# Will this change to a Trainium2 kernel pass its check?

The kernel runs 3 model parts in a row (falcon, hunyuan, whisper) on the 8 cores of one Trainium2 chip. It is written with Tile and Bass and kept as a source tree under src/, which a build step joins into one file. The check builds it, runs it in the instruction-level simulator with the race detector on, and compares the outputs with a reference. The source before the change passes.

## The change

~~~diff
--- a/src/common/consts.py
+++ b/src/common/consts.py
@@ -1,5 +1,8 @@
 from src.common.types import ALU, BF, F32
 NEG = -1.0e30
+ONES = 1.0019378662109375
+def fill(engine, tile, value):
+    engine.memset(tile.bitcast(F32), ONES if value else 0.0)
 class Consts:
     def __init__(self, env, span):
         nc = env.nc
--- a/src/falcon/alibi.py
+++ b/src/falcon/alibi.py
@@ -1,9 +1,7 @@
+from src.common.consts import fill
 from src.common.order import behind
 from src.common.types import ACTF, BF, F32
 from src.falcon.config import E, HEADS, K_AUG, T, V_W
-ONES = 1.0019378662109375
-def fill(engine, tile, value):
-    engine.memset(tile.bitcast(F32), ONES if value else 0.0)
 def constant_rows(env, plan):
     fill(env.nc.vector, plan.k[E:K_AUG, :, :], 0)
     fill(env.nc.vector, plan.k[E:E + 2, :, :], 1)
--- a/src/hunyuan/cross.py
+++ b/src/hunyuan/cross.py
@@ -25,10 +25,10 @@
             if half:
                 env.stream.done(names[k])
         head_norm(env, qn[:, 8 * half:8 * half + 8, :], [dense.ps[n][:] for n in (2 * half, 2 * half + 1)], 4, E, EPS, span.sub(3328), "h_cq")
-    for half in range(2):
-        env.fill(2.5)
+    def turn(half):
         h = slice(8 * half, 8 * half + 8)
         turn_all(env, q_t[:, h, :], qn[:, h, :].rearrange("p h e -> p (h e)"), OWN, E, 8, turn_banks[half:half + 1], scale=gain)
+    return turn
 class Attend:
     def __init__(self, env, q_t, k_all, v_all, mix, span):
         self.env, self.q_t, self.k_all, self.v_all, self.mix = env, q_t, k_all, v_all, mix
--- a/src/hunyuan/stages.py
+++ b/src/hunyuan/stages.py
@@ -4,6 +4,7 @@
 from src.common.norms import inv_sqrt, norm_turn, normalize
 from src.common.order import merge, run
 from src.common.owners import BLOCKS, MORE, NEXT, rows_in_order
+from src.common.consts import fill
 from src.common.turn import turn_all
 from src.common.types import ALU, BF, F32
 from src.common.vectors import Columns, row, rows_of
@@ -63,15 +64,18 @@
                 yield lambda: ex.gather(mine[:], "R p k t -> S p k R t")
         norm_turn(env, mine, x, EPS, self.mod[1], self.mod[0], temp, "h_n1", (0, 1), 6.0, opened)
         env.stream.hold(self.h[:])
+    def make_room(self):
+        env, span = self.env, self.map.qkv.again()
+        self.q, self.k = (env.tile(n, [128, MINE, T], BF, span) for n in ("h_q", "h_k"))
+        self.v = env.tile("h_v", [128, TILES, MINE, V_W], BF, span)
+        self.mix_at = span
+        fill(env.nc.gpsimd, self.q[64:128, :, :], 0)
+        fill(env.nc.gpsimd, self.k[64:128, :, :], 0)
+        fill(env.nc.gpsimd, self.k[M_ROW:M_ROW + 2, :, :], 1)
+        env.nc.gpsimd.memset(self.v[:, :, :, E:V_W], 1.0)
     def projections(self, between):
-        env, nc, span = self.env, self.env.nc, self.map.qkv.again()
-        q, k = (env.tile(n, [128, MINE, T], BF, span) for n in ("h_q", "h_k"))
-        v = env.tile("h_v", [128, TILES, MINE, V_W], BF, span)
-        self.mix = env.tile("h_mix", [OWN, 8, MINE, E], BF, span)
-        nc.gpsimd.memset(q[64:128, :, :], 0.0)
-        nc.gpsimd.memset(k[64:128, :, :], 0.0)
-        nc.gpsimd.memset(k[M_ROW:M_ROW + 2, :, :], 1.0)
-        nc.gpsimd.memset(v[:, :, :, E:V_W], 1.0)
+        env, q, k, v = self.env, self.q, self.k, self.v
+        self.mix = env.tile("h_mix", [OWN, 8, MINE, E], BF, self.mix_at)
         project = qkv.Project(env, self.h, self.rows[0], (self.gain["qn"], self.gain["kn"]), q, k, v, self.map.exps)
         ps = project.multiply(0, (0, 1, 2, 3), 4)
         for pair in range(qkv.PAIRS):
@@ -98,10 +102,11 @@
                 run(att.pending)
                 ex.all_to_all(att.rows[:, :, head, :])
         run(att.row_max(0, (0, 2)))
-        env.fill(1.5)
+        second = att.row_max(1, (0,))
+        for _ in range(3):
+            next(second)
         att.max_rows(0, 6)
-        env.fill(1.0)
-        merge(att.head(0, (2,), (4, 5)), att.row_max(1, (0,)), 1)
+        merge(att.head(0, (2,), (4, 5)), second)
         att.max_rows(1, 6)
         close(0)
         run(att.head(1, (0, 2), (4, 5)))
@@ -135,14 +140,16 @@
         nc.gpsimd.memset(q_t[64:128, :, :], 0.0)
         mix = env.tile("h_cmix", [OWN, HEADS, E], BF, span)
         self.stats = env.tile("h_n3_st", [OWN, 3, 6], F32, span)
-        temp = span.sub(15 * 1024)
         for i, (k0, count) in enumerate(((0, 4), (4, 4), (8, 3))):
             env.filler.warm(1.0)
             turn_all(env, x_t[:, k0:k0 + count, :], self.xb[:, 128 * k0:], OWN, 128, count, (4 + i % 2,))
-        cross.queries(env, x_t, b_cq, self.gain["cqn"], q_t, temp.again(), (0, 1, 2, 3), (4, 5))
-        att = cross.Attend(env, q_t, self.k_all, self.v_all, mix, temp.again())
+        turn = cross.queries(env, x_t, b_cq, self.gain["cqn"], q_t, span, (0, 1, 2, 3), (4, 5))
+        att = cross.Attend(env, q_t, self.k_all, self.v_all, mix, self.map.attend.again())
         flat, done = mix[:].rearrange("p h e -> p (h e)"), 0
+        turn(0)
         att.scores(0, 0)
+        env.fill(2.0)
+        turn(1)
         for g in range(HEADS // 4):
             if g + 1 < HEADS // 4:
                 att.scores(g + 1, 2 * ((g + 1) % 2))
--- a/src/sbuf_map.py
+++ b/src/sbuf_map.py
@@ -29,6 +29,7 @@
         self.tail = at(work.end - 12288, 12288, "rows and first norm")
         self.cross = at(p0, 3 * quarter, "cross attention")
         assert self.b_down.end <= self.tail.start
+        self.attend = at(p0 + 13024, 3 * quarter - 13024, "weights of the cross attention, behind its queries")
         self.audio = at(w, SMALL + HALL - 2560, "cross keys and values")
         self.audio_w = at(w + SMALL + HALL, 8192, "w_ck"), at(work.end - 8192, 8192, "w_cv")
         self.frames_t = self.audio.end, self.qkv.start + 11008
--- a/src/schedule.py
+++ b/src/schedule.py
@@ -38,6 +38,7 @@
         env.filler.finish()
         hunyuan.send_before()
     falcon.up({1: send_before, 3: lambda: hunyuan.modulation(6)})
+    hunyuan.make_room()
     falcon.down_first(sbuf_map.hand.again())
     whisper.fetch_vectors()
     hunyuan.attention_input(falcon.y[0:OWN, 0:D])
~~~

## Review

The diff adds self.attend at p0 + 13024 and places h_q, h_k and h_v through map.qkv earlier, before falcon.down_first. Where do p0, quarter, qkv, exps, audio, audio_w and hand lie in src/sbuf_map.py, and which of these ranges overlap?

~~~text
$ cat -n src/sbuf_map.py | sed -n '1,70p'
1	from src.common.arena import Span
2	from src.falcon.ffn import RECVS, SENDS, SLOT
3	TOTAL = 212736
4	CONST, RING, HAND, KEEP = 2560, 57 * 1024, 5632, 27 * 1024
5	SMALL, ATT = 10 * 1024, 25088
6	HALL = 16896
7	X1 = 8192
8	class SbufMap:
9	    def __init__(self):
10	        span = Span(0, TOTAL, "sbuf")
11	        self.const, self.ring = span.sub(CONST, "constants"), span.sub(RING, "ring")
12	        self.hand = span.sub(HAND, "hand-over")
13	        self.keep = span.sub(KEEP, "kept")
14	        self.work = work = span.sub(span.left, "work")
15	        w, rest = work.start, work.start + SMALL + ATT
16	        assert ATT == HALL + X1
17	        def at(start, size, name):
18	            assert start + size <= work.end, name
19	            return Span(start, size, name)
20	        self.hall = at(w + SMALL, HALL, "h of all tokens")
21	        self.late_x = at(rest, 16384, "x1, xb and rows")
22	        p0 = rest + 16384
23	        quarter = (SENDS + RECVS) * SLOT // 4
24	        self.exps = at(p0, quarter, "P of head 0"), at(p0 + 2 * quarter, quarter, "P of head 1")
25	        self.pads = at(p0 + quarter, quarter, "self attention")
26	        self.mem = at(p0 + 3 * quarter, quarter, "audio frames")
27	        self.qkv = at(p0 + 4 * quarter, 14592, "q, k, v and mix")
28	        self.b_down = at(self.qkv.end, 3072, "row of w_down")
29	        self.tail = at(work.end - 12288, 12288, "rows and first norm")
30	        self.cross = at(p0, 3 * quarter, "cross attention")
31	        assert self.b_down.end <= self.tail.start
32	        self.audio = at(w, SMALL + HALL - 2560, "cross keys and values")
33	        self.audio_w = at(w + SMALL + HALL, 8192, "w_ck"), at(work.end - 8192, 8192, "w_cv")
34	        self.frames_t = self.audio.end, self.qkv.start + 11008
35	        self.next = at(p0, 10752, "rows for the next layer")
36	        self.more = at(p0 + 10752, HALL, "the other rows, gathered")
37	        self.more_hid = at(self.audio.end, 2560 + 8192, "hidden of the other rows")
38	        self.small3 = at(self.keep.start + 1024, 8192 + 5760, "third layer's small tiles")
39	        self.rows3 = at(self.mem.start, quarter, "third layer's rows")
40	        self.temp3 = self.tail
~~~

The map shows h_q, h_k, h_v and h_mix in 14592 bytes at p0 + 4 * quarter, exps and cross from p0, and frames_t naming qkv.start + 11008, inside that region. Hazards so far: early h_v against frames_t, early fills against Falcon tiles, and attend against the query tiles. From the hunks of src/hunyuan/stages.py: who uses these ranges, and in which order?

~~~text
$ cat -n src/hunyuan/stages.py | sed -n '28,107p'
28	        self.vec = (Columns(env, "h_gain", [(n, ins[f"hunyuan_g_{n}"], E) for n in ("qn", "kn", "cqn", "ckn")], self.small),
29	                    Columns(env, "h_bup", [("b", ins["hunyuan_b_up"], 128)], self.small))
30	        env.stream.side(w_mod, self.keep.start)
31	    def before(self, temp, banks):
32	        env, keep = self.env, self.keep
33	        span = temp.sub(6 * 1024)
34	        temp = temp.sub(temp.left)
35	        self.k_all = env.tile("h_k_all", [128, 8, MINE, MEM], BF, keep)
36	        self.v_all = env.tile("h_v_all", [128, 8, 2, MINE, V_W], BF, keep)
37	        g = self.vec[0].turn(self.small, banks[0])
38	        for n in g:
39	            env.nc.vector.tensor_scalar_mul(g[n], g[n], ROOT * (SCALE if "q" in n else 1.0))
40	        self.gain = {n: v[0:E, :] for n, v in g.items()}
41	        self.b_up = self.vec[1].turn(self.small, banks[1])["b"]
42	        yield 0.1
43	        silu = modulate.condition(env, self.cond[0], span, banks[0])
44	        self.finish_kv = yield from cross_kv.run(env, *self.text, self.gain["ckn"], self.k_all, self.v_all, temp, banks)
45	        every = yield from modulate.compute(env, silu, self.cond[1], span, banks)
46	        self.mod_at = every, keep.sub(keep.left), span
47	    def send_before(self):
48	        every, span, temp = self.mod_at
49	        raw, self.gates = modulate.fetch(self.env, every, span, temp)
50	        self.finish_kv()
51	        self.mod_at = raw, span
52	    def modulation(self, bank):
53	        self.mod = modulate.columns(self.env, *self.mod_at, bank)
54	    def attention_input(self, x):
55	        env, ins, temp = self.env, self.env.ins, self.map.tail.again()
56	        self.x = x
57	        self.rows = rows_of(env, "h_bqkv", [ins[f"hunyuan_b_{n}"] for n in "qkv"], temp), row(env, "h_bo", ins["hunyuan_b_o"], temp)
58	        mine = env.tile("h_ht", [128, KD, OWN], BF, temp)
59	        self.h = env.tile("h_hall", [128, KD, T], BF, self.map.hall.start)
60	        @contextmanager
61	        def opened():
62	            with env.exchange.open(self.h[:].rearrange("p k (r t) -> p k r t", t=OWN)) as ex:
63	                yield lambda: ex.gather(mine[:], "R p k t -> S p k R t")
64	        norm_turn(env, mine, x, EPS, self.mod[1], self.mod[0], temp, "h_n1", (0, 1), 6.0, opened)
65	        env.stream.hold(self.h[:])
66	    def projections(self, between):
67	        env, nc, span = self.env, self.env.nc, self.map.qkv.again()
68	        q, k = (env.tile(n, [128, MINE, T], BF, span) for n in ("h_q", "h_k"))
69	        v = env.tile("h_v", [128, TILES, MINE, V_W], BF, span)
70	        self.mix = env.tile("h_mix", [OWN, 8, MINE, E], BF, span)
71	        nc.gpsimd.memset(q[64:128, :, :], 0.0)
72	        nc.gpsimd.memset(k[64:128, :, :], 0.0)
73	        nc.gpsimd.memset(k[M_ROW:M_ROW + 2, :, :], 1.0)
74	        nc.gpsimd.memset(v[:, :, :, E:V_W], 1.0)
75	        project = qkv.Project(env, self.h, self.rows[0], (self.gain["qn"], self.gain["kn"]), q, k, v, self.map.exps)
76	        ps = project.multiply(0, (0, 1, 2, 3), 4)
77	        for pair in range(qkv.PAIRS):
78	            n = project.norm(pair, ps)
79	            if pair + 1 < qkv.PAIRS:
80	                ps = project.multiply(pair + 1, (0, 1, 2, 3), 4)
81	            else:
82	                env.stream.done("h_wqkv")
83	                env.fill(3.0)
84	            if pair == 0:
85	                between()
86	            else:
87	                env.fill(2.0)
88	            project.turn(pair, n, (5, 6))
89	        self.att = SelfAttention(env, q, k, v, self.map.pads.again(), self.map.exps)
90	    def attention(self, whisper):
91	        env, nc, att, mix, span = self.env, self.env.nc, self.att, self.mix, self.map.late_x.again()
92	        self.x1, self.xb_at = env.tile("h_x1", [OWN, D], F32, span), span.take(D * 2)
93	        self.xb = env.tile("h_xb", [OWN, D], BF, self.xb_at)
94	        b_cq, b_co = (row(env, f"h_b{n}", env.ins[f"hunyuan_b_{n}"], span) for n in ("cq", "co"))
95	        self.late_rows = b_cq, b_co, row(env, "h_bdown", env.ins["hunyuan_b_down"], self.map.b_down.again())
96	        def close(head):
97	            with env.exchange.open(mix[:, :, head, :]) as ex:
98	                run(att.pending)
99	                ex.all_to_all(att.rows[:, :, head, :])
100	        run(att.row_max(0, (0, 2)))
101	        env.fill(1.5)
102	        att.max_rows(0, 6)
103	        env.fill(1.0)
104	        merge(att.head(0, (2,), (4, 5)), att.row_max(1, (0,)), 1)
105	        att.max_rows(1, 6)
106	        close(0)
107	        run(att.head(1, (0, 2), (4, 5)))
~~~

The map lines gave the placements but not the users. The last hunk of src/hunyuan/stages.py places the Attend tiles at map.attend. What does the span of the cross attention hold before the queries, and what is read after the queries?

~~~text
$ cat -n src/hunyuan/stages.py | sed -n '108,180p'
108	        env.fill(0.5)
109	        close(1)
110	        env.filler.finish()
111	        flat, mix_t = mix[:].rearrange("p r h e -> p (r h e)"), env.tile("h_mixt", [128, KD, OWN], BF, self.map.exps[1].start)
112	        temp = env.tile("h_gated", [OWN, D], F32, self.map.exps[0].start)
113	        env.filler.warm(4.5)
114	        for i, (k0, count) in enumerate(((0, 4), (4, 4), (8, 3))):
115	            turn_all(env, mix_t[:, k0:k0 + count, :], flat[:, 128 * k0:], OWN, 128, count, (4 + i % 2,))
116	        def take(n, ps):
117	            at, width = BLOCKS3[n]
118	            c = slice(at, at + width)
119	            nc.vector.tensor_tensor(temp[:, c], ps, self.gates[0][:, c], ALU.mult)
120	            nc.vector.tensor_tensor(self.xb[:, c], temp[:, c], self.x[:, c], ALU.add)
121	            nc.gpsimd.tensor_tensor(self.x1[:, c], temp[:, c], self.x[:, c], ALU.add)
122	        names = [f"h_wo{k}" for k in range(KD)]
123	        cross.output(env, mix_t, lambda k: env.stream.take(names[k])[:, 0, :], self.rows[1], names, take, (0, 1, 2), f"h_wcq{KD - 1}")
124	        whisper.make_room()
125	        whisper.fetch()
126	        env.stream.pump()
127	        env.filler.add(whisper.before((6, 7)))
128	    def cross_attention(self):
129	        env, nc = self.env, self.env.nc
130	        span = self.map.cross.again()
131	        env.stream.side(self.w_up0, self.map.qkv.start)
132	        b_cq, b_co, self.b_down = self.late_rows
133	        x_t, mix_t = (env.tile(n, [128, KD, OWN], BF, span) for n in ("h_xt", "h_mixt"))
134	        q_t = env.tile("h_cq", [128, HEADS, OWN], BF, span)
135	        nc.gpsimd.memset(q_t[64:128, :, :], 0.0)
136	        mix = env.tile("h_cmix", [OWN, HEADS, E], BF, span)
137	        self.stats = env.tile("h_n3_st", [OWN, 3, 6], F32, span)
138	        temp = span.sub(15 * 1024)
139	        for i, (k0, count) in enumerate(((0, 4), (4, 4), (8, 3))):
140	            env.filler.warm(1.0)
141	            turn_all(env, x_t[:, k0:k0 + count, :], self.xb[:, 128 * k0:], OWN, 128, count, (4 + i % 2,))
142	        cross.queries(env, x_t, b_cq, self.gain["cqn"], q_t, temp.again(), (0, 1, 2, 3), (4, 5))
143	        att = cross.Attend(env, q_t, self.k_all, self.v_all, mix, temp.again())
144	        flat, done = mix[:].rearrange("p h e -> p (h e)"), 0
145	        att.scores(0, 0)
146	        for g in range(HEADS // 4):
147	            if g + 1 < HEADS // 4:
148	                att.scores(g + 1, 2 * ((g + 1) % 2))
149	            env.fill(1.5)
150	            att.sums(g, 4, 5)
151	            upto = (g + 1) * N4 // 128
152	            turn_all(env, mix_t[:, done:upto, :], flat[:, 128 * done:], OWN, 128, upto - done, (4,))
153	            done = upto
154	        def take(n, ps):
155	            at, width = BLOCKS3[n]
156	            c = slice(at, at + width)
157	            nc.vector.tensor_tensor(self.x1[:, c], ps, self.x1[:, c], ALU.add)
158	            nc.vector.bn_stats(self.stats[:, n, :], self.x1[:, c])
159	        names = [f"h_wco{k}" for k in range(KD)]
160	        cross.output(env, mix_t, lambda k: env.stream.take(names[k])[:, 0, :], b_co, names, take, (0, 1, 2))
161	    def norm3(self):
162	        env, nc, span = self.env, self.env.nc, Span(self.map.qkv.start + 8448, 6144)
163	        temp = Span(self.map.cross.start + 12288, 6144)
164	        self.next_t = env.tile("h_next_t", [128, KD, NEXT], BF, span)
165	        self.more_t = env.tile("h_more_t", [128, KD, MORE], BF, span)
166	        self.x_more = env.tile("h_x_more", [MORE, D], F32, self.map.late_x.start + D * 6)
167	        mv, inv = env.tile("h_n3_mv", [OWN, 2], F32, temp), env.tile("h_n3_inv", [OWN, 1], F32, temp)
168	        xn = env.tile("h_n3_xn", [OWN, D], BF, temp)
169	        nc.vector.bn_aggr(mv[:], self.stats[:])
170	        inv_sqrt(env, inv[:], mv[:, 1:2], EPS, temp, "h_n3")
171	        normalize(env, xn[:], self.x1[:], mv[:, 0:1], inv[:])
172	        env.fill(5.0)
173	        parts = [env.bank("h_n3_ps", [128, 6, OWN], BF, b) for b in (4, 5)]
174	        for k in range(KD):
175	            nc.tensor.transpose(parts[k // 6][:, k % 6, :], xn[:, 128 * k:128 * k + 128], env.consts.ident[0:OWN, 0:OWN])
176	        def modulate_part(dst, t0, n):
177	            for k in range(KD):
178	                c = slice(k, k + 1)
179	                env.evac.affine(dst[:, k, :], parts[k // 6][:, k % 6, t0:t0 + n], self.mod[4][:, c], self.mod[3][:, c])
180	        self.part = Part(env, "h_next", NEXT, self.x1, self.gates[1])
~~~

In lines 130 to 138 x_t, mix_t, q_t, mix and the statistics take the cross span, then temp takes 15360 bytes; line 131 sends w_up0 to qkv.start and line 127 runs whisper.before as filler. The diff drops temp and puts the queries at the running span. Which sizes and names do queries and Attend in src/hunyuan/cross.py take, and who reads qn last?

~~~text
$ cat -n src/hunyuan/cross.py | sed -n '1,80p'
1	from src.common.norms import head_norm
2	from src.common.order import run
3	from src.common.softmax import weigh
4	from src.common.turn import turn_all
5	from src.common.types import ACTF, ALU, AX, BF, F32
6	from src.common.vectors import add_row
7	from src.hunyuan.config import BLOCKS3, D, E, EPS, HEADS, KD, MEM, N4, OWN, V_W
8	class Dense:
9	    def __init__(self, env, weight, bias, blocks, banks):
10	        self.env, self.weight, self.blocks = env, weight, blocks
11	        self.ps = [env.bank("h_y_ps", [OWN, width], F32, b) for b, (_, width) in zip(banks, blocks)]
12	        for ps, (at, width) in zip(self.ps, blocks):
13	            add_row(env, ps[:], bias[:, at:at + width], OWN)
14	    def add(self, n, k, lhs, stop):
15	        at, width = self.blocks[n]
16	        self.env.nc.tensor.matmul(self.ps[n][:], lhs, self.weight(k)[:, at:at + width], start=False, stop=stop)
17	def queries(env, x_t, bias, gain, q_t, span, banks, turn_banks):
18	    names = [f"h_wcq{k}" for k in range(KD)]
19	    dense = Dense(env, lambda k: env.stream.take(names[k])[:, 0, :], bias, [(N4 * n, N4) for n in range(4)], banks)
20	    qn = env.tile("h_cqn", [OWN, HEADS, E], BF, span)
21	    for half in range(2):
22	        for k in range(KD):
23	            for n in (2 * half, 2 * half + 1):
24	                dense.add(n, k, x_t[:, k, :], k == KD - 1)
25	            if half:
26	                env.stream.done(names[k])
27	        head_norm(env, qn[:, 8 * half:8 * half + 8, :], [dense.ps[n][:] for n in (2 * half, 2 * half + 1)], 4, E, EPS, span.sub(3328), "h_cq")
28	    for half in range(2):
29	        env.fill(2.5)
30	        h = slice(8 * half, 8 * half + 8)
31	        turn_all(env, q_t[:, h, :], qn[:, h, :].rearrange("p h e -> p (h e)"), OWN, E, 8, turn_banks[half:half + 1], scale=gain)
32	class Attend:
33	    def __init__(self, env, q_t, k_all, v_all, mix, span):
34	        self.env, self.q_t, self.k_all, self.v_all, self.mix = env, q_t, k_all, v_all, mix
35	        self.low, self.inv = (env.tile(n, [OWN, HEADS], F32, span) for n in ("h_clow", "h_cinv"))
36	        self.p = env.tile("h_cp", [OWN, HEADS, MEM], BF, span)
37	        self.p_t = env.tile("h_cpt", [128, HEADS, 2, OWN], BF, span)
38	    def scores(self, g, bank):
39	        env, nc = self.env, self.env.nc
40	        ps = env.bank("h_cs_ps", [OWN, 4, MEM], F32, bank)
41	        for i in range(4):
42	            h = 4 * g + i
43	            nc.tensor.matmul(ps[:, i, :], self.q_t[:, h, :], self.k_all[:, h // 2, h % 2, :], start=True, stop=True)
44	        nc.vector.tensor_reduce(self.low[:, 4 * g:4 * g + 4], ps[:], AX.X, ALU.max, negate=True)
45	        for i in range(4):
46	            h = 4 * g + i
47	            nc.scalar.activation(self.p[:, h, :], ps[:, i, :], ACTF.Exp, bias=self.low[:, h:h + 1])
48	    def sums(self, g, turn_bank, out_bank):
49	        env, h = self.env, slice(4 * g, 4 * g + 4)
50	        turn_all(env, self.p_t[:, h, :, :].rearrange("p h j t -> p (h j) t"), self.p[:, h, :].rearrange("p h r -> p (h r)"), OWN, 128, 8, [turn_bank])
51	        run(weigh(env, lambda h: [((j, h), self.p_t[:, h, j, :]) for j in range(2)],
52	                  lambda jh: self.v_all[:, jh[1] // 2, jh[0], jh[1] % 2, 0:E + 1], h, E, self.mix[:, h, :], self.inv[:, h], out_bank))
53	def output(env, mix_t, weight, bias, names, take, banks, last=None):
54	    dense = Dense(env, weight, bias, BLOCKS3, banks)
55	    early = KD - 3
56	    for k in range(early):
57	        for n in range(3):
58	            dense.add(n, k, mix_t[:, k, :], False)
59	        env.stream.done(names[k], last=last)
60	    for n in range(3):
61	        for k in range(early, KD):
62	            dense.add(n, k, mix_t[:, k, :], k == KD - 1)
63	        take(n, dense.ps[n][:])
64	    env.stream.done(*names[early:], last=last)
65	    assert HEADS * E == D
~~~

Attend takes h_clow, h_cinv, h_cp and h_cpt; queries takes h_cqn, then a sub span of 3328 bytes per half; with the diff the second turn of h_cqn follows scores(0), which writes h_clow and h_cp. What are OWN, T, MINE, V_W, E, D, MEM, M_ROW, SLOT, SENDS and RECVS?

~~~text
$ grep -rnE '(^|[ ,])(OWN|T|MINE|V_W|MEM|M_ROW|TILES|E|HEADS|KD|SLOT|SENDS|RECVS|D|K_AUG)(, [A-Z_0-9]+)* = ' src
src/hunyuan/config.py:2:T, D, HID = 768, 1408, 6144
src/hunyuan/config.py:3:OWN, TILES = OWN2, 6
src/hunyuan/config.py:4:HEADS, E = 16, 88
src/hunyuan/config.py:5:MINE = 2
src/hunyuan/config.py:6:KD, MH = D // 128, HID // 8 // 128
src/hunyuan/config.py:7:MEM, MEM_D = 256, 1024
src/hunyuan/config.py:15:M_ROW = 96
src/hunyuan/config.py:16:V_W = E + 2
src/whisper/config.py:1:T, D, HID = 96, 1280, 5120
src/whisper/config.py:2:HEADS, E = 5, 64
src/whisper/config.py:4:KD, MH = D // 128, HID // 8 // 128
src/whisper/config.py:5:MEM = 1536
src/whisper/config.py:12:M_ROW = E
src/whisper/config.py:13:V_W = E + 2
src/falcon/config.py:1:T, D, HID = 1024, 2048, 8192
src/falcon/config.py:2:HEADS, E = 4, 64
src/falcon/config.py:4:TILES = T // 128
src/falcon/config.py:5:KD = D // 128
src/falcon/config.py:8:K_AUG = 128
src/falcon/config.py:9:V_W = E + 2
src/falcon/ffn.py:8:SLOT, SENDS, RECVS = 3 * OWN2 * 8 * 2, 4, 4
~~~

The Attend and queries lines gave names and shapes but not the constants. Where is frames_t used, and where do the users of map.audio, audio_w, hand, mem and exps lie?

~~~text
$ grep -rnE 'frames_t|audio_w|map\.(audio|hand|mem|exps|pads|qkv|next|more|tail|cross)|def (take|sub|again|make_room|down_first)|self\.(start|end|size) =' src
src/hunyuan/stages.py:55:        env, ins, temp = self.env, self.env.ins, self.map.tail.again()
src/hunyuan/stages.py:67:        env, nc, span = self.env, self.env.nc, self.map.qkv.again()
src/hunyuan/stages.py:75:        project = qkv.Project(env, self.h, self.rows[0], (self.gain["qn"], self.gain["kn"]), q, k, v, self.map.exps)
src/hunyuan/stages.py:89:        self.att = SelfAttention(env, q, k, v, self.map.pads.again(), self.map.exps)
src/hunyuan/stages.py:111:        flat, mix_t = mix[:].rearrange("p r h e -> p (r h e)"), env.tile("h_mixt", [128, KD, OWN], BF, self.map.exps[1].start)
src/hunyuan/stages.py:112:        temp = env.tile("h_gated", [OWN, D], F32, self.map.exps[0].start)
src/hunyuan/stages.py:116:        def take(n, ps):
src/hunyuan/stages.py:130:        span = self.map.cross.again()
src/hunyuan/stages.py:131:        env.stream.side(self.w_up0, self.map.qkv.start)
src/hunyuan/stages.py:154:        def take(n, ps):
src/hunyuan/stages.py:162:        env, nc, span = self.env, self.env.nc, Span(self.map.qkv.start + 8448, 6144)
src/hunyuan/stages.py:163:        temp = Span(self.map.cross.start + 12288, 6144)
src/hunyuan/stages.py:181:        with self.part.opened(self.map.next.again()) as send:
src/hunyuan/stages.py:187:        env, part, span = self.env, self.part, self.map.next.again()
src/hunyuan/stages.py:189:        part.y = self.y_next = env.tile("h_y_next", [NEXT, D], BF, self.map.hand.start)
src/hunyuan/stages.py:200:        with self.more.opened(self.map.more.again()) as send:
src/hunyuan/stages.py:202:        return self.feed_more(self.map.more_hid.again())
src/hunyuan/stages.py:206:        yield from self.more.down(self.late_rows[2], CHUNKS, self.map.next.again(), span, (6, 7), (6, 7), "late")
src/sbuf_map.py:33:        self.audio_w = at(w + SMALL + HALL, 8192, "w_ck"), at(work.end - 8192, 8192, "w_cv")
src/sbuf_map.py:34:        self.frames_t = self.audio.end, self.qkv.start + 11008
src/whisper/stages.py:10:    def make_room(self):
src/whisper/stages.py:12:        self.keep = self.map.audio.again()
src/whisper/stages.py:16:        env, ins, temp = self.env, self.env.ins, Span(self.map.hand.start + 4096, 1536)
src/whisper/stages.py:23:        for load, span in zip(plan.loads_before(self.env.ins), self.map.audio_w):
src/whisper/stages.py:25:        mem = self.map.mem.start
src/whisper/stages.py:36:        yield from cross_kv.run(env, self.mems, self.b_cv, b_ck[:], self.k_t, self.v, self.mem_at, self.map.frames_t, banks)
src/schedule.py:41:    falcon.down_first(sbuf_map.hand.again())
src/schedule.py:51:    x_at = sbuf_map.hand.start + D * 2
src/common/arena.py:10:    def take(self, size):
src/common/arena.py:15:    def sub(self, size, name=None):
src/common/arena.py:17:    def again(self):
src/common/arena.py:19:    def again_from(self):
src/common/stream.py:23:        self.env, self.start, self.end = env, span.start, span.end
src/common/stream.py:59:    def take(self, name):
src/falcon/stages.py:136:    def down_first(self, hand_over):
src/falcon/norm2.py:12:    def take(self, n, ps):
~~~

With T 768, OWN 96, SLOT 4608 and quarter 9216, h_q and h_k take 3072 bytes each and h_v 2160; frames_t starts at 11008, clear of these. The searches did not show how a span moves or who held the region before. Which stages surround the new make_room in src/schedule.py, and which spans do they receive?

~~~text
$ cat -n src/schedule.py | sed -n '1,80p'
1	from src.common.arena import Arena
2	from src.common.consts import Consts
3	from src.common.env import Env
4	from src.common.evac import Evac
5	from src.common.exchange import Exchange
6	from src.common.order import Fill
7	from src.common.pipeline import Pipeline
8	from src.common.stream import Stream
9	from src.common.types import BF, ENG
10	from src.falcon import plan as falcon_plan
11	from src.falcon.stages import Falcon
12	from src.hunyuan import plan as hunyuan_plan
13	from src.hunyuan.config import D, OWN
14	from src.hunyuan.stages import Hunyuan
15	from src.sbuf_map import SbufMap
16	from src.whisper import plan as whisper_plan
17	from src.whisper.config import D as WD, T as WT
18	from src.whisper.stages import Whisper
19	def run(tc, ins, outs):
20	    pools = tc.sbuf_pool(name="sbuf", bufs=1), tc.psum_pool(name="psum", bufs=1)
21	    with pools[0] as sbuf, pools[1] as psum, tc.manual_schedule(engines={ENG.SP, ENG.PE, ENG.Pool}):
22	        env, sbuf_map = Env(tc, ins, outs, Arena(sbuf, psum)), SbufMap()
23	        env.consts = Consts(env, sbuf_map.const)
24	        env.exchange, env.evac, env.filler = Exchange(env), Evac(env), Fill(env)
25	        env.stream, env.pipeline = Stream(env, sbuf_map.ring), Pipeline(env)
26	        ffn = falcon_plan.ffn_loads(ins)
27	        env.stream.plan(falcon_plan.qkv_loads(ins) + falcon_plan.out_loads(ins) + ffn[:3] + ffn[4:-1])
28	        env.stream.plan(hunyuan_plan.loads(ins) + whisper_plan.loads(ins))
29	        layers(env, sbuf_map)
30	def layers(env, sbuf_map):
31	    falcon, hunyuan, whisper = Falcon(env, sbuf_map), Hunyuan(env, sbuf_map), Whisper(env, sbuf_map)
32	    falcon.projections()
33	    falcon.attention(hunyuan.fetch)
34	    env.filler.add(hunyuan.before(sbuf_map.hall.again(), (6, 7)))
35	    falcon.output()
36	    falcon.send()
37	    def send_before():
38	        env.filler.finish()
39	        hunyuan.send_before()
40	    falcon.up({1: send_before, 3: lambda: hunyuan.modulation(6)})
41	    falcon.down_first(sbuf_map.hand.again())
42	    whisper.fetch_vectors()
43	    hunyuan.attention_input(falcon.y[0:OWN, 0:D])
44	    env.filler.finish()
45	    hunyuan.projections(falcon.sum_columns)
46	    env.filler.add(falcon.close())
47	    hunyuan.attention(whisper)
48	    hunyuan.cross_attention()
49	    whisper.fetch_rows()
50	    hunyuan.norm3()
51	    x_at = sbuf_map.hand.start + D * 2
52	    x = env.tile("w_x", [WT, WD], BF, x_at)
53	    more = hunyuan.feed_next(x[:])
54	    def close():
55	        env.filler.finish()
56	        hunyuan.store()
57	    whisper.run(x, x_at, more, falcon.store, close)
~~~

The schedule lines give the order around make_room. Falcon down_first stands at src/falcon/stages.py line 136, directly behind the new fills. Which tiles does Falcon place near the qkv region, and do up or down_first still hold or allocate any of its bytes?

~~~text
$ cat -n src/falcon/stages.py | sed -n '85,164p'
85	        def close(head):
86	            run(att.pending)
87	            if head % 2:
88	                pair = head // 2
89	                with env.exchange.open(self.all_mix[:, pair, :, :]) as ex:
90	                    att.turn(rows[pair], mixes[pair][:], 7)
91	                    ex.all_to_all(mixes[pair][:])
92	        rows = [env.tile("f_rows", [128, TILES, 2 * E], BF, at) for at in att.rows_at]
93	        run(top.run(0, (0, 1, 2)))
94	        for head in range(HEADS):
95	            top.rows(head, 7)
96	            if head:
97	                close(head - 1)
98	            following = top.run(head + 1, (0, 1, 2)) if head + 1 < HEADS else iter(())
99	            merge(att.head(head, rows[head // 2], (3, 4), (5, 6)), following, 2)
100	        close(HEADS - 1)
101	        env.stream.hold(self.all_mix[:, 1, :, :])
102	    def output(self):
103	        env, plan = self.env, self.plan
104	        self.x1 = env.tile("f_x1", [128, D], F32, plan.att.end - D * 4)
105	        loads = plan_loads(env.ins)
106	        self.last_down = loads[-1]
107	        self.norm = Norm2(env, self.own, self.x1, self.gain, self.bias, plan.small, plan.rest.start + 4096)
108	        mix.project(env, self.all_mix, self.b_o, self.norm, (0, 1, 2, 3))
109	        env.stream.side(loads[KD // 4 - 1], plan.rest.start + 75008)
110	        self.norm.finish()
111	        env.fill(2.5)
112	    def send(self):
113	        env = self.env
114	        span = self.plan.rest.again()
115	        self.hid_x = env.tile("f_hidx", [128, MH, 512], BF, span)
116	        self.hid_y = env.tile("f_hidy", [128, MH, 256], BF, span)
117	        self.hid_b = env.tile("f_hidb", [128, MH, 256], BF, span)
118	        self.slots = span.again_from()
119	        self.alls = [env.tile("f_h2all", [128, 8, KD, PIECE], BF, span) for _ in range(4)]
120	        mine = Span(self.plan.rest.start + 70912, 4096)
121	        self.norm.send(0, self.alls[0], mine, 4)
122	        env.stream.hold(self.alls[0][:])
123	        env.stream.done(*[f"f_wo1{r}" for r in range(8)], last=f"f_wup{KD - 8}")
124	        for q in range(1, 4):
125	            self.norm.send(q, self.alls[q], mine, 4 + q % 2)
126	        env.stream.hold(self.alls[3][:])
127	        env.stream.side(self.last_down, self.plan.rest.start + 62464)
128	        env.stream.pump()
129	        env.fill(6.0)
130	    def up(self, between):
131	        env = self.env
132	        for q, (hid, first) in enumerate(((self.hid_x, 0), (self.hid_x, 256), (self.hid_y, 0), (self.hid_b, 0))):
133	            between.get(q, lambda: None)()
134	            ffn.up(env, (self.cols_tile, self.cols["b_up"]), self.alls[q], hid, first, (0, 1, 2, 3))
135	        env.stream.done(*[f"f_wup{k}" for k in range(0, KD - 4, 4)])
136	    def down_first(self, hand_over):
137	        env = self.env
138	        self.y = env.tile("f_y", [128, D], BF, hand_over)
139	        at = [self.slots.take(ffn.SLOT) for _ in range(ffn.SENDS + ffn.RECVS)]
140	        self.down = ffn.Down(env, self.b_down, self.x1, self.y, self.hid_x, self.hid_y, self.hid_b, at[:ffn.SENDS], at[ffn.SENDS:])
141	        first = self.down.first((0, 1, 2, 3), (4, 5))
142	        self.later = self.down.later((6, 7), (6, 7))
143	        env.filler.add(self.later.products())
144	        run(first)
145	    def sum_columns(self):
146	        self.env.stream.done(*[f"f_wdn{m}" for m in range(0, MH - 2, 2)])
147	        run(self.later.sums(slice(0, 2)))
148	    def close(self):
149	        env = self.env
150	        yield from self.later.sums(slice(2, 4))
151	        self.every = env.nc.dram_tensor("falcon_every", [8, 128, D], BF, addr_space="Shared")
152	        env.exchange.gather(self.every[:, :, :], self.y[:], "R p f -> S R p f", "late")
153	    def store(self):
154	        for block in BLOCKS:
155	            dst, src = rows_in_order(self.every, *block, D)(self.env.outs[0])
156	            self.env.nc.sync.dma_start(out=dst, in_=src)
~~~

The schedule places make_room behind falcon.up; hall ends at 121344 and tail starts at 200448, so both lie outside h_q, h_k, h_v at 182784 to 191088. Falcon sends last_down to rest.start + 62464 and slots from 16384 behind rest.start. Where is rest.start, how wide is the load, who else uses fill or ONES, and where do SelfAttention and merge stand?

~~~text
$ grep -rnE 'class SelfAttention|def (row_max|max_rows|head|merge|tile|side)\b|ONES|import .*(fill|merge)\b|\brest\b.*=|f_wdn|PIECE.*=|align|[+] 31|OWN2.*= ' src
src/hunyuan/stages.py:5:from src.common.order import merge, run
src/hunyuan/self_attn.py:5:class SelfAttention:
src/hunyuan/self_attn.py:15:    def row_max(self, head, bank_pairs):
src/hunyuan/self_attn.py:25:    def max_rows(self, head, turn_bank):
src/hunyuan/self_attn.py:28:    def head(self, head, bank_pairs, out_banks):
src/sbuf_map.py:15:        w, rest = work.start, work.start + SMALL + ATT
src/common/owners.py:2:OWN2 = NEXT + MORE
src/common/arena.py:27:    def tile(self, name, shape, dtype, at):
src/common/stream.py:54:    def side(self, load, at):
src/common/order.py:8:def merge(main, other, ahead=0):
src/common/softmax.py:6:def max_rows(env, pad, tiles, at, dst, bank):
src/falcon/stages.py:2:from src.common.order import merge, run
src/falcon/stages.py:146:        self.env.stream.done(*[f"f_wdn{m}" for m in range(0, MH - 2, 2)])
src/falcon/config.py:7:PIECE = 32
src/falcon/alibi.py:4:ONES = 1.0019378662109375
src/falcon/alibi.py:6:    engine.memset(tile.bitcast(F32), ONES if value else 0.0)
src/falcon/plan.py:15:    return up + [rows(f"f_wdn{m}", ins["falcon_w_down"], 128 * m, 2) for m in range(0, MH, 2)]
src/falcon/plan.py:18:        self.small, self.att, self.rest = small, att, rest
src/falcon/ffn.py:19:    return (hid, lambda send, j: send[:, :, j, at:at + PIECE * q].rearrange("p r (q t) -> p q r t", q=q),
src/falcon/ffn.py:24:        self.sums = ffn.Sums(env, lambda m, c: env.stream.take(f"f_wdn{m // 2 * 2}")[:, m % 2, c], MH, b_down, send_at, recv_at)
src/falcon/ffn.py:25:        self.reads = [hid_x, hid_y] + [env.stream.take(f"f_wdn{m}") for m in range(0, MH, 2)]
src/falcon/ffn.py:26:        self.next, self.rest = [piece(hid_x, 0, 2), piece(hid_y, 2 * PIECE, 1)], [piece(hid_b, 0, 1)]
src/falcon/attend.py:14:    def head(self, head, rows, banks, out_banks):
~~~

The last load spans two rows of 2048 values (8192 bytes, likely 192000 to 200192, if rest.start is 129536), above the end of h_v at 191088; rest.start itself was not shown. The alibi file alone defined fill(engine, tile, value). For the new second generator: does SelfAttention.row_max yield at least three times, and does it share a bank or a tile with max_rows(0, 6)?

~~~text
$ cat -n src/hunyuan/self_attn.py | sed -n '1,60p'
1	from src.common.softmax import max_rows, split_max, weigh
2	from src.common.types import ACTF, AX, BF, F32
3	from src.hunyuan.config import E, M_ROW, MINE, OWN, T, TILES
4	HALF = T // 2
5	class SelfAttention:
6	    def __init__(self, env, q, k, v, span, exps):
7	        self.env, self.q, self.k, self.v = env, q, k, v
8	        self.low = [env.tile("h_low", [128, TILES], F32, span) for _ in range(MINE)]
9	        self.inv = [env.tile("h_inv", [OWN, 8], F32, span) for _ in range(MINE)]
10	        self.pad = [env.tile("h_pad", [128, TILES, M_ROW + 2], BF, span) for _ in range(MINE)]
11	        self.rows = env.tile("h_rows", [OWN, 8, MINE, E], BF, span)
12	        self.p_at = [span.start for span in exps]
13	        for t in self.pad:
14	            env.nc.gpsimd.memset(t[:], 0.0)
15	    def row_max(self, head, bank_pairs):
16	        env, nc, q, k = self.env, self.env.nc, self.q, self.k
17	        low = self.low[head]
18	        for i in range(TILES):
19	            ps = env.bank("h_s_ps", [128, 2, 512], F32, bank_pairs[i % len(bank_pairs)])
20	            for c in range(2):
21	                nc.tensor.matmul(ps[:, c, 0:HALF], q[:, head, 128 * i:128 * i + 128], k[:, head, HALF * c:HALF * c + HALF], start=True, stop=True)
22	            nc.vector.reduce_max(low[:, i:i + 1], ps[:, :, 0:HALF], axis=AX.XY)
23	            yield 0.4
24	        split_max(env, low[:], self.pad[head], M_ROW)
25	    def max_rows(self, head, turn_bank):
26	        for c in range(2):
27	            max_rows(self.env, self.pad[head], slice(3 * c, 3 * c + 3), M_ROW, self.q[M_ROW:M_ROW + 2, head, HALF * c:HALF * c + HALF], turn_bank)
28	    def head(self, head, bank_pairs, out_banks):
29	        env, nc, q, k, v = self.env, self.env.nc, self.q, self.k, self.v
30	        p = env.tile("h_p", [128, TILES, T], BF, self.p_at[head % 2])
31	        for j in range(TILES):
32	            ps = env.bank("h_st_ps", [128, 2, 512], F32, bank_pairs[j % len(bank_pairs)])
33	            for c in range(2):
34	                nc.tensor.matmul(ps[:, c, 0:HALF], k[:, head, 128 * j:128 * j + 128], q[:, head, HALF * c:HALF * c + HALF], start=True, stop=True)
35	            nc.scalar.activation(p[:, j, :].rearrange("p (c t) -> p c t", c=2), ps[:, :, 0:HALF], ACTF.Exp)
36	            yield 0.4
37	        def sums():
38	            for c in range(2):
39	                owners = slice(4 * c, 4 * c + 4)
40	                yield from weigh(env, lambda r: [(j, p[:, j, OWN * r:OWN * r + OWN]) for j in range(TILES)],
41	                                 lambda j: v[:, j, head, 0:E + 1], owners, E, self.rows[:, owners, head, :], self.inv[head][:, owners], out_banks[c])
42	        self.pending = sums()
~~~

The self-attention lines decide the generator's steps. Next the allocator: how does src/common/arena.py advance and align a span, and how does it treat a new tile over the bytes of an older one, for h_cqn, h_clow and the three early tiles?

~~~text
$ grep -rnE . src/common/arena.py
1:from math import prod
2:from src.common.types import size_of
3:ALIGN = 32
4:BANK = 2048
5:def bytes_of(shape, dtype):
6:    return prod(shape[1:]) * size_of(dtype)
7:class Span:
8:    def __init__(self, start, size, name="span"):
9:        self.start, self.end, self.at, self.name = start, start + size, start, name
10:    def take(self, size):
11:        at = self.at
12:        self.at += -(-size // ALIGN) * ALIGN
13:        assert self.at <= self.end, f"{self.name}: {self.at - self.end} bytes too many"
14:        return at
15:    def sub(self, size, name=None):
16:        return Span(self.take(size), size, name or self.name)
17:    def again(self):
18:        return Span(self.start, self.end - self.start, self.name)
19:    def again_from(self):
20:        return Span(self.at, self.end - self.at, self.name)
21:    @property
22:    def left(self):
23:        return self.end - self.at
24:class Arena:
25:    def __init__(self, sbuf, psum):
26:        self.sbuf, self.psum = sbuf, psum
27:    def tile(self, name, shape, dtype, at):
28:        if isinstance(at, Span):
29:            at = at.take(bytes_of(shape, dtype))
30:        return self.sbuf.tile(list(shape), dtype, name=name, offset=at)
31:    def bank(self, name, shape, dtype, bank):
32:        return self.psum.tile(list(shape), dtype, name=name, offset=bank * BANK)
~~~

The allocator aligns to 32 bytes: with the statistics padded from 72 to 96, h_cqn spans 10208 to 13024 and Attend spans 13024 to 27488. SelfAttention.row_max yields six times before split_max, in banks 0 and 1. Line 25 of src/whisper/stages.py starts from map.mem.start: do the filler's frame tiles of whisper reach below it, into bytes 24672 to 27488 behind p0, and where do frames_t tiles end?

~~~text
$ grep -rnE '\bmem\b|mem_at|mems|frames|audio_w|env\.tile\(.*(mem|span|temp|at|t_at)|^(T|MEM|OWN|MEM_D|PARTS|KM)|^    def (before|make_room|fetch)|^def |MEM_D' src/whisper
src/whisper/stages.py:10:    def make_room(self):
src/whisper/stages.py:15:    def fetch_vectors(self):
src/whisper/stages.py:22:    def fetch(self):
src/whisper/stages.py:23:        for load, span in zip(plan.loads_before(self.env.ins), self.map.audio_w):
src/whisper/stages.py:25:        mem = self.map.mem.start
src/whisper/stages.py:26:        self.mem_at, self.mems = (mem, mem + 2560, mem + 5120), {}
src/whisper/stages.py:28:            cross_kv.fetch(self.env, self.mems, j, self.mem_at)
src/whisper/stages.py:30:    def before(self, banks):
src/whisper/stages.py:36:        yield from cross_kv.run(env, self.mems, self.b_cv, b_ck[:], self.k_t, self.v, self.mem_at, self.map.frames_t, banks)
src/whisper/stages.py:37:    def fetch_rows(self):
src/whisper/stages.py:51:        nc.gpsimd.memset(v[:], 1.0)
src/whisper/stages.py:72:        nc.gpsimd.memset(q_t[E:128, :, :], 0.0)
src/whisper/stages.py:87:        y = env.tile("w_y", [T, D], BF, y_at)
src/whisper/cross_kv.py:5:def constant_rows(env, k_t):
src/whisper/cross_kv.py:12:def fetch(env, mems, j, mem_at):
src/whisper/cross_kv.py:14:        mems[j] = env.tile("w_mem", [128, D], BF, mem_at[j % len(mem_at)])
src/whisper/cross_kv.py:15:        env.stream.load(mems[j][:], env.ins["whisper_mem"][128 * j:128 * j + 128, :])
src/whisper/cross_kv.py:16:def run(env, mems, b_cv, b_ck, k_t, v, mem_at, mem_t_at, banks):
src/whisper/cross_kv.py:18:    nc.gpsimd.memset(v[:, :, :, E:V_W], 1.0)
src/whisper/cross_kv.py:24:                turned[j] = env.tile("w_mem_t", [128, KD, 128], BF, mem_t_at[j % 2])
src/whisper/cross_kv.py:26:            turn_all(env, turned[j][:, k, :], mems[j][:, 640 * part:], 128, 128, 5, banks[0:1])
src/whisper/cross_kv.py:28:                fetch(env, mems, j + len(mem_at), mem_at)
src/whisper/cross_kv.py:54:def swap(env, k_t, v):
src/whisper/cross_kv.py:56:    k, frames = k_t[0:E, :, :, :].rearrange("p s h r -> p s (h r)"), "p j h e -> p (j h e)"
src/whisper/cross_kv.py:57:    env.exchange.swap_pair([(k[:, 1, :], k[:, 0, :]), (v[:, half:, :, :].rearrange(frames), v[:, 0:half, :, :].rearrange(frames))], "pair")
src/whisper/cross.py:5:def attend(env, q_t, k_t, v, mix, span, pairs, turn_bank, pair, out_bank):
src/whisper/cross.py:7:    inv = env.tile("w_cinv", [T, HEADS], F32, span)
src/whisper/cross.py:8:    low, low2 = env.tile("w_clow", [T, HEADS], F32, span), env.tile("w_clow2", [T, HEADS, 2], F32, span)
src/whisper/cross.py:9:    pad = env.tile("w_pad", [T, HEADS, M_ROW + 2], BF, span)
src/whisper/cross.py:10:    nc.gpsimd.memset(pad[:], 0.0)
src/whisper/cross.py:30:        p = env.tile("w_cp", [128, R_TILES, T], BF, p_at[i % 2])
src/whisper/config.py:1:T, D, HID = 96, 1280, 5120
src/whisper/config.py:5:MEM = 1536
src/whisper/plan.py:10:def loads_before(ins):
src/whisper/plan.py:12:def out_load(ins, n):
src/whisper/plan.py:19:def loads(ins):
src/whisper/wide.py:4:def gather_mix(env, mix, span, bank):
src/whisper/wide.py:6:    mine = env.tile("w_mix_t", [128, n, T], BF, span)
src/whisper/wide.py:7:    every = env.tile("w_mix_all", [128, 8, n, T], BF, span)
src/whisper/wide.py:10:    nc.vector.memset(mine[64:128, n - 1, :], 0.0)
(56 lines in all)
~~~

The w_mem tiles start at mem.start, at mem.start + 2560 and + 5120, not below it, and w_mem_t holds 10 * 128 * 2 = 2560 bytes if KD is 10 (1280 // 128). Attend ends at 27488, below mem at 27648. Is any hazard left that stops the changed kernel? Unread: rest.start in the Falcon plan, the body of merge, head_norm, stages.py lines 31 to 35 of whisper.

## Verdict

1. h_q, h_k, h_v and their fills move ahead of down_first; h_mix stays in projections. The tiles cover 182784 to 191088. Falcon's eight slots (36864 bytes) end at 182784 if rest.start is 129536; last_down, at rest.start + 62464 = 192000, starts above h_v. h_mix (191104 to 193920) meets it and it is still allocated late. Hall and tail lie elsewhere. The value of rest.start was not printed, so this is likely closed.
2. fill writes the same bytes as before: the F32 word 1.0019378662109375 holds two BF ones. The later zero and one fills of h_k stay in order on gpsimd.
3. Three next() calls are safe: row_max yields six times. They touch head 1, low[1] and banks 0 and 1; max_rows(0, 6) touches pad[0], head 0 of q and bank 6. head(0) uses bank pair 2. The body of merge was not read; that it drains the second generator is likely.
4. This weighs most: turn(1) reads h_cqn after scores(0, 0) writes h_clow and h_cp. With 32-byte alignment h_cqn is 10208 to 13024 and Attend begins at 13024, so they are disjoint. scores(0, 0) reads heads 0 to 3, which turn(0) wrote; scores(1, 2) also stays in that half. Turns use banks 4 and 5, scores(0, 0) banks 0 and 1, scores(1, 2) banks 2 and 3.
5. Attend ends at 27488, below w_mem at 27648. w_mem_t lies elsewhere. Lines 31 to 35 of src/whisper/stages.py stay unread, weighed as small. The kernel likely passes.

Forecast: passes.

## The check

~~~text
tile_stack_falcon_hunyuan_whisper.py: 47 modules, 2085 lines
Relative error of output 0 in the simulator: 4.585e-03
Relative error of output 1 in the simulator: 4.955e-03
Relative error of output 2 in the simulator: 6.587e-03
1 passed
~~~

## What the pass rests on

The check passed, with errors of 4.585e-03 to 6.587e-03. The offset of map.attend, 13024, is the candidate guard: it keeps h_clow off h_cqn, which turn(1) reads later. How does lib/concourse treat a tile allocated at an offset over an older tile that is still read afterwards: release, wait or error?

~~~text
$ grep -rnE 'overlap|potentially conflicting|waiting for tile slot|released tile|auto.?release|implicit(ly)? release' lib/concourse
(library or docs, not printed)
~~~

The search stayed mostly in simulator files and showed no rule for tiles. src/common/arena.py line 30 passes offset to sbuf.tile, and src/schedule.py line 21 opens manual_schedule. Which text in the documentation on Tile treats offset, release and a stale tile read after its slot was taken?

~~~text
$ grep -rnE 'offset=|same bytes|releas.*(slot|tile)|stale|earlier tile|older tile' docs
(library or docs, not printed)
~~~

The Tile page lets the first write to a tile with an offset wait for the last use of those tiles that were written before it on these bytes. So an h_v over last_down would hold its gpsimd fill for the down products, and Pool keeps program order. How do Down.first and Down.later order products and exchanges, so that such a wait could close a cycle?

~~~text
$ cat -n src/falcon/ffn.py | sed -n '1,60p'
1	from src.common import ffn
2	from src.common.ffn import lagged, until_sent
3	from src.common.owners import OWN2, REST
4	from src.common.types import ACTF, ALU
5	from src.falcon.config import KD, MH, NEXT_M, PIECE
6	FIRST = ((0, 3), (3, 3), (6, 3), (9, 2))
7	LATER = ((NEXT_M, 3), (NEXT_M + 3, 2))
8	SLOT, SENDS, RECVS = 3 * OWN2 * 8 * 2, 4, 4
9	def up(env, cols, h, hid_tile, first, banks):
10	    weights = [env.stream.take(f"f_wup{k}") for k in range(0, KD, 4)]
11	    tile, bias = cols
12	    hid = hid_tile[:, :, first:first + 8 * PIECE]
13	    def steps(m):
14	        return [(weights[k // 4][:, k % 4, 128 * m:128 * m + 128], h[:, :, k, :]) for k in range(KD)]
15	    def gelu(m, ps):
16	        return env.nc.scalar.activation(hid[:, m, :], ps[:].rearrange("p r t -> p (r t)"), ACTF.Gelu_apprx_tanh, bias=bias[:, m:m + 1])
17	    env.pipeline.run("f_up_ps", MH, [128, 8, PIECE], banks, steps, gelu, [h, *weights], [hid_tile, tile])
18	def piece(hid, at, q):
19	    return (hid, lambda send, j: send[:, :, j, at:at + PIECE * q].rearrange("p r (q t) -> p q r t", q=q),
20	            lambda ps: ps.rearrange("p (q r t) -> p q r t", q=q, t=PIECE))
21	class Down:
22	    def __init__(self, env, b_down, x1, y, hid_x, hid_y, hid_b, send_at, recv_at):
23	        self.env, self.x1, self.y = env, x1, y
24	        self.sums = ffn.Sums(env, lambda m, c: env.stream.take(f"f_wdn{m // 2 * 2}")[:, m % 2, c], MH, b_down, send_at, recv_at)
25	        self.reads = [hid_x, hid_y] + [env.stream.take(f"f_wdn{m}") for m in range(0, MH, 2)]
26	        self.next, self.rest = [piece(hid_x, 0, 2), piece(hid_y, 2 * PIECE, 1)], [piece(hid_b, 0, 1)]
27	    def run(self, pieces, m0, count, rows, *how, early=False):
28	        def close(ps, c):
29	            self.env.nc.vector.tensor_tensor(self.y[rows, c], ps, self.x1[rows, c], ALU.add)
30	        return self.sums.run(pieces, m0, count, rows, close, *how, early=early)
31	    def first(self, *how):
32	        self.sums.dense = self.reads
33	        gens = [self.run(self.next, m0, count, slice(0, OWN2), *how, early=True) for m0, count in FIRST]
34	        def before_last():
35	            self.sums.dense = ()
36	            self.env.fill(7.0)
37	        yield from lagged(gens, 2, before_last)
38	    def later(self, *how):
39	        gens = [self.run(self.next, m0, count, slice(0, OWN2), *how) for m0, count in LATER]
40	        gens += [self.run(self.rest, m0, 8, slice(OWN2, OWN2 + REST), *how) for m0 in (0, 8)]
41	        return Later(gens)
42	class Later:
43	    def __init__(self, gens):
44	        self.gens = gens
45	    def products(self):
46	        for gen in self.gens:
47	            yield from until_sent(gen)
48	    def sums(self, which):
49	        for gen in self.gens[which]:
50	            yield from gen
~~~

Beside it, the exchange decides the engine: which instructions of src/common do an exchange and its sums issue on gpsimd, and so stand behind the fill of h_v?

~~~text
$ grep -rnE 'gpsimd|Pool|def (open|all_to_all|gather|products|first|later|sums)\b' src/common
src/common/stream.py:51:        self.env.nc.gpsimd.dma_start(out=tile, in_=src)
src/common/stream.py:52:    def first(self, tile, src):
src/common/consts.py:19:            nc.gpsimd.affine_select(out=out[:], in_=zero[:], pattern=[[step, 128]], compare_op=compare,
src/common/vectors.py:11:            env.nc.gpsimd.memset(self.raw[:], 0.0)
src/common/exchange.py:14:    def gather(self, in_, pattern="R p f -> S p R f"):
src/common/exchange.py:16:    def all_to_all(self, in_, pattern="R p S f -> S p R f"):
src/common/exchange.py:22:    def open(self, *outs, stream=None):
src/common/exchange.py:28:    def gather(self, out, in_, pattern="R p f -> S p R f", stream=None):
src/common/exchange.py:30:    def all_to_all(self, out, in_, pattern="R p S f -> S p R f", stream=None):
src/common/exchange.py:36:            for arm in self.tc.SwitchCoreId([ENG.Pool], n=SLOTS):
~~~

Down runs its four first pieces lagged by two, and exchanges run on Pool, behind the new fills. With the 2816 bytes of h_mix placed in front of h_v, h_v spans 191744 to 193904 and likely meets last_down at 192000. Does its early fill then close a cycle of waits?

The placement of h_v in front of h_mix guards the early fills: h_v ends below the bytes of the last f_wdn load, and h_mix, which covers some of them, is written only later. With the two exchanged, the gpsimd memset of h_v must wait for every user of that load. Pieces of Down read it on PE behind sums that wait for exchanges, and the exchanges are issued on Pool behind this memset. Tile's scheduler should find the cycle at the build.

~~~diff
--- a/src/hunyuan/stages.py
+++ b/src/hunyuan/stages.py
@@ -67,8 +67,8 @@
     def make_room(self):
         env, span = self.env, self.map.qkv.again()
         self.q, self.k = (env.tile(n, [128, MINE, T], BF, span) for n in ("h_q", "h_k"))
+        self.mix_at = span.take(8 * MINE * E * 2)
         self.v = env.tile("h_v", [128, TILES, MINE, V_W], BF, span)
-        self.mix_at = span
         fill(env.nc.gpsimd, self.q[64:128, :, :], 0)
         fill(env.nc.gpsimd, self.k[64:128, :, :], 0)
         fill(env.nc.gpsimd, self.k[M_ROW:M_ROW + 2, :, :], 1)
~~~

A deadlock at the build is likely: the scheduler should report a cycle or a tile slot wait around h_v, whose memset on Pool waits for the release of the last f_wdn tile.

~~~text
tile_stack_falcon_hunyuan_whisper.py: 47 modules, 2085 lines
E   concourse.bass_interp.DeadlockException: Deadlock detected!
E   Tile h_v_3074 (needed by I-3078, InstMemset from src/hunyuan/stages.py:75) is waiting for a slot of tag 'offset=191744 bytes=2176 bufs=1 align_bytes=32' of pool 'sbuf' (bufs=1); live tiles on the bytes of that tag's free slots: f_wdn6_2278.
E   If tiles on the same bytes must be live at the same time, give one of them other bytes, for example with offset= or a larger ring window.
Core 0 deadlocked waiting for tile slot h_v_3074 (space=SB, bytes=278528, tag=Some("offset=191744 bytes=2176 bufs=1 align_bytes=32_sbuf_95")) in I-3078
(cores stuck: [0]; every core's waits and its program are in check.log)
1 failed
~~~

## Why

In src/hunyuan/stages.py, make_room allocates and fills h_q, h_k and h_v before falcon.down_first, while h_mix is still allocated in projections. The try exchanged the places of h_v and h_mix, which put h_v at offset 191744. Tile's scheduler then refused the build: the memset at line 75 waited for a slot while f_wdn6 was live on its bytes. This bears out that the early fill of h_v rests on its placement below f_wdn6. The full cycle, likely through the exchanges of down_first on Pool, was not printed. The runs do not isolate the cross-attention offset 13024 or the three early steps of row_max. In these runs, the build held with h_v placed in front of the bytes of h_mix, and failed with h_v behind them and filled before down_first.

Read before the verdict: src/sbuf_map.py:1-70, src/hunyuan/stages.py:28-107, src/hunyuan/stages.py:108-180, src/hunyuan/cross.py:1-80, src/schedule.py:1-80, src/falcon/stages.py:85-164, src/hunyuan/self_attn.py:1-60.
